# Will this change to a Trainium2 kernel pass its check?

The kernel runs 3 model parts in a row (persimmon, moonl, qwen317) on the 8 cores of one Trainium2 chip. It is written with Tile and Bass and kept as a source tree under src/, which a build step joins into one file. The check builds it, runs it in the instruction-level simulator with the race detector on, and compares the outputs with a reference. The source before the change passes.

## The change

~~~diff
--- a/src/common/places.py
+++ b/src/common/places.py
@@ -19,12 +19,12 @@
     "w_o": (16, *(W + 24 + 16 * a for a in range(4))),
     "w_up": (16, *(W + 88.5 + 16 * m for m in range(2))),
     "w_down": (8, W, W + 8, W + 16, W + 120.5),
-    "h": (24, A), "b_qkv": (1.5, A + 59.5), "bias": (1.5, W + 124.5), "moments": (1 / 32, W + 126), "first_moments": (1 / 32, W + 126.125), "all_moments": (1 / 16, W + 126.25), "b_col": (1, W + 126.5),
+    "h": (24, A), "b_qkv": (1.5, A + 59.5), "bias": (1.5, W + 124.5), "moments": (1 / 32, A + 56.5), "first_moments": (1 / 32, A + 56.625), "all_moments": (1 / 16, A + 56.75), "b_col": (1, A + 57),
     "x": (4, *(W + 88.5 + 4 * i for i in range(6))), "n1": (4, *(W + 112.5 + 4 * i for i in range(3))),
-    "qkT": (6, A + 24), "v": (3, A + 30), "sq": (2, A + 33, A + 35), "qn": (2, A + 37, A + 39), "turned": (1, A + 41, A + 42),
-    "tmp": (2, A + 43, A + 45), "p": (1.5, A + 47, A + 48.5, A + 50), "pT": (1.5, A + 51.5, A + 53, A + 54.5),
+    "qT": (6, A + 24), "kT": (3, A + 30), "v": (3, A + 33), "sq": (2, A + 36), "qn": (2, A + 38, A + 40), "turned": (1, A + 42, A + 43),
+    "tmp": (2, A + 44), "p": (1.5, A + 47, A + 48.5, A + 50), "pT": (1.5, A + 51.5, A + 53, A + 54.5),
     "one": (1 / 32, *(A + 56 + i / 32 for i in range(16))), "mix_out": (3, A + 56.5), "mix_in": (3, A + 59.5),
-    "cs": (0.5, A + 33), "gains": (0.5, A + 35),
+    "cs": (0.5, A + 46), "gains": (0.5, A + 46.5),
     "x1": (8, A + 24), "n2": (4, A + 32), "h2": (3, A + 36), "h2_all": (24, A),
     "hid": (12, A + 39), "relu": (1.5, A + 51, A + 52.5, A + 54), "y0": (4, A + 51),
     "part": (6, A + 56, A + 32), "arrived": (6, *(A + 6 * a for a in range(4))),
@@ -44,7 +44,7 @@
 }
 QWEN = {
     "k_past": (4, W + 106.5, W + 110.5, W + 84, A + 10), "v_past": (16, W),
-    "kT": (8, W + 16, A + 24), "q_w_qkv": (16, W + 60), "q_w_o": (8, W + 76),
+    "q_kT": (8, W + 16, A + 24), "q_w_qkv": (16, W + 60), "q_w_o": (8, W + 76),
     "q_sums": (1 / 32, A + 61), "q_sq": (1, A + 22.5), "q_n": (4, W + 119), "q_hT_own": (0.5, W + 123), "q_hT": (4, W + 24),
     "q_h": (4, W + 31), "q_part": (1, W + 35), "q_arrived": (8, W + 36), "q_y2": (1, W + 44), "q_one": (0.125, W + 45),
     "q_qk": (1, W + 45.125), "q_u": (1, W + 46.125), "q_t": (1, W + 47.125), "q_sq2": (1, W + 48.125), "q_qkv": (0.75, W + 49.125),
--- a/src/persimmon/attention.py
+++ b/src/persimmon/attention.py
@@ -3,16 +3,14 @@
 from src.common.arena import Banks
 from src.common.types import BF, CORES, F32, P
 from src.persimmon import config as c
-from src.persimmon import heads, ln1, qkv
+from src.persimmon import heads, ln1, loads, qkv
 BEHIND, AHEAD = 2, 2
 def scores(ctx, plan, i, h, ring):
     nc, n = ctx.nc, 128 * (i + 1)
-    pair, lo = h // 2, 64 * (h % 2)
-    q = plan.qkT[lo : lo + 64, pair, 128 * i : 128 * i + 128]
     s = ring.next([P, max(n, 512)], F32)
     for a in range(0, n, 512):
         b = min(a + 512, n)
-        nc.tensor.matmul(s[:, a:b], q, plan.qkT[lo : lo + 64, c.PAIRS + pair, a:b], start=True, stop=b < n)
+        nc.tensor.matmul(s[:, a:b], plan.qT[:, h, 128 * i : 128 * i + 128], plan.kT[:, h // 2, a:b], start=True, stop=b < n)
     nc.tensor.matmul(s[:, n - 128 : n], ctx.const.ident[:], ctx.const.mask[:], start=False, stop=True)
     return s
 def turn_p(ctx, i, p, ps_t):
@@ -26,7 +24,8 @@
         ctx.nc.tensor.matmul(out[lo : lo + 64, :], plan.v[:, k, 64 * h : 64 * h + 64], pT[:, k, :], start=k == 0, stop=k == i)
 def run(ctx, plan, begin_next):
     nc = ctx.nc
-    plan.qkT = ctx.tile("qkT", [P, 2 * c.PAIRS, c.TOKENS], BF)
+    plan.qT, plan.kT = ctx.tile("qT", [P, c.MY_HEADS, c.TOKENS], BF), ctx.tile("kT", [P, c.PAIRS, c.TOKENS], BF)
+    nc.vector.memset(plan.qT[:], 0.0)
     plan.v = ctx.tile("v", [P, c.TILES, c.MY_COLS], BF)
     plan.send = ctx.tile("mix_out", [P, CORES, c.PAIRS, c.TILES, 16], BF)
     plan.h = ctx.tile("h", [P, c.KT, c.TOKENS], BF)
@@ -54,6 +53,8 @@
             ln1.transpose(ctx, plan, 0, normed[0], half, early, on)
         ln1.share_moments(ctx, plan)
         order.behind(ctx, ctx.const.widen_first(), plan.own_moments, "DVE takes the moments ahead of the vectors")
+        ctx.stream.hold(plan.moments_arrived)
+        loads.o(ctx, plan)
         qkv.bias_rows(ctx, plan, Banks(ctx, "bias", [6, 7]))
         qkv.scale_weights(ctx, plan)
         for i in range(AHEAD):
--- a/src/persimmon/ln1.py
+++ b/src/persimmon/ln1.py
@@ -12,7 +12,7 @@
     own = ctx.tile("moments", [c.MY_TOKENS, 2], F32)
     plan.own_moments = moments(ctx, plan.x, own)
     plan.moments = ctx.tile("all_moments", [P, c.TILES, 2], F32)
-    exchange.gather(ctx, "moments", plan.moments[:], own[:], "R (i j) f -> S (R j) i f", j=OWN)
+    plan.moments_arrived = exchange.gather(ctx, "moments", plan.moments[:], own[:], "R (i j) f -> S (R j) i f", j=OWN)
 def rows(ctx, plan, i):
     n = ctx.tile("n1", [P, c.WIDTH], BF)
     if i == 0:
--- a/src/persimmon/qkv.py
+++ b/src/persimmon/qkv.py
@@ -31,7 +31,10 @@
         if n % 2:
             nc.tensor.matmul(out[:], self.ctx.const.ones[:], plan.bias[:, lo:hi, :], start=False, stop=True)
 def transpose(ctx, plan, i, rows, ps_t):
-    ps = ps_t.next([P, 4, P], BF)
+    ps, cols = ps_t.next([P, 4, P], BF), slice(128 * i, 128 * i + 128)
     turn.blocks(ctx, ps, rows, 0, 4)
-    evac.copy(ctx, plan.qkT[:, :, 128 * i : 128 * i + 128], ps[:], on="act")
+    evac.copy(ctx, plan.kT[:, :, cols], ps[:, 2:4, :], on="act")
+    for par, on in enumerate(("act", "dve")):
+        half = slice(64 * par, 64 * par + 64)
+        evac.copy(ctx, plan.qT[half, par::2, cols], ps[half, 0:2, :], on=on)
 
--- a/src/qwen317/loads.py
+++ b/src/qwen317/loads.py
@@ -22,7 +22,7 @@
     return k_past
 def turn_keys(ctx, plan, quarter, k_past, ring):
     if quarter == 0:
-        plan.kT = [ctx.tile("kT", [P, 8, c.PAST], BF) for _ in range(2)]
+        plan.kT = [ctx.tile("q_kT", [P, 8, c.PAST], BF) for _ in range(2)]
     for b in range(0, 4, 2):
         ps = ring.next([P, 2, c.PAST], BF)
         for a in range(2):
--- a/src/schedule.py
+++ b/src/schedule.py
@@ -26,7 +26,6 @@
     loads.own_rows(ctx, plan)
     loads.biases(ctx, plan)
     ctx.const.rest(ctx)
-    loads.o(ctx, plan)
     attention.run(ctx, plan, oproj.begin(ctx, plan))
     loads.up(ctx, plan)
     loads.down(ctx, plan)
~~~

## Review

The diff moves many places, splits qkT into a zero-padded qT and a kT, and moves loads.o behind a hold on the gathered moments. The first question is where each tile lies in the arena and which named places share bytes with the moved ones.

~~~text
$ cat -n src/common/places.py | sed -n '1,75p'
1	SBUF_KB = 207.5
2	W, A = 16.5, 145.0
3	def _const(byte, size):
4	    return (size / 1024, byte / 1024)
5	CONST = {
6	    "ident": _const(0, 256), "mask": _const(256, 256), "ones": _const(512, 256), "pick": _const(768, 32),
7	    "vec": _const(800, 480), "eps": (32 / 1024, 1280 / 1024, 1312 / 1024), "own16": _const(1344, 32), "own": _const(1376, 192),
8	    "source": _const(9248, 64), "vec_rows": _const(1632, 256), "vec_raw": _const(1888, 256), "pick_i": _const(2848, 1152),
9	    "stats": (160 / 1024, *((2144 + 160 * i) / 1024 for i in range(4))),
10	    "rows": _const(4000, 4096),
11	    "x_own": _const(8096, 4096),
12	    "q_raw": _const(8096, 1024), "own_row": _const(9120, 64), "head": _const(9184, 32), "head_block": _const(9216, 32),
13	    "table": _const(12192, 3072), "swing": _const(15264, 1536),
14	    "m_turn_k": _const(12192, 512), "m_turn_q": _const(12704, 512), "m_cs": _const(13216, 256),
15	    "q_table": _const(13472, 2048), "of_batch": _const(15520, 1024),
16	}
17	PERSIMMON = {
18	    "w_qkv_in": (24, W + 24), "w_qkv": (24, W),
19	    "w_o": (16, *(W + 24 + 16 * a for a in range(4))),
20	    "w_up": (16, *(W + 88.5 + 16 * m for m in range(2))),
21	    "w_down": (8, W, W + 8, W + 16, W + 120.5),
22	    "h": (24, A), "b_qkv": (1.5, A + 59.5), "bias": (1.5, W + 124.5), "moments": (1 / 32, W + 126), "first_moments": (1 / 32, W + 126.125), "all_moments": (1 / 16, W + 126.25), "b_col": (1, W + 126.5),
23	    "x": (4, *(W + 88.5 + 4 * i for i in range(6))), "n1": (4, *(W + 112.5 + 4 * i for i in range(3))),
24	    "qkT": (6, A + 24), "v": (3, A + 30), "sq": (2, A + 33, A + 35), "qn": (2, A + 37, A + 39), "turned": (1, A + 41, A + 42),
25	    "tmp": (2, A + 43, A + 45), "p": (1.5, A + 47, A + 48.5, A + 50), "pT": (1.5, A + 51.5, A + 53, A + 54.5),
26	    "one": (1 / 32, *(A + 56 + i / 32 for i in range(16))), "mix_out": (3, A + 56.5), "mix_in": (3, A + 59.5),
27	    "cs": (0.5, A + 33), "gains": (0.5, A + 35),
28	    "x1": (8, A + 24), "n2": (4, A + 32), "h2": (3, A + 36), "h2_all": (24, A),
29	    "hid": (12, A + 39), "relu": (1.5, A + 51, A + 52.5, A + 54), "y0": (4, A + 51),
30	    "part": (6, A + 56, A + 32), "arrived": (6, *(A + 6 * a for a in range(4))),
31	}
32	MOONL = {
33	    "m_w_q": (54, W + 24), "m_w_kv": (10.5, W + 78),
34	    "m_w_lift": (18, W + 88.5), "m_w_kT": (9, W + 106.5),
35	    "m_w_o": (12, W, W + 12, A + 39),
36	    "m_w_gu": (24, W + 24), "m_w_down": (12, W + 48),
37	    "m_n1": (3, W + 115.5), "m_h": (2, W + 118.5), "m_lat_own": (1, W + 120.5), "m_lat": (5, A), "m_latT": (5, A + 5),
38	    "m_qT": (2, A + 10), "m_rot": (1.5, A + 12), "m_t1": (3, A + 13.5), "m_t2": (3, W + 121.5), "m_rotT": (1, W + 124.5),
39	    "m_qL": (5.75, A + 32), "m_p": (1.25, A + 56, A + 57.25, A + 58.5), "m_pT": (2, A + 18, A + 20), "m_mixL": (5.75, A + 24),
40	    "m_mixT": (2, A + 30), "m_one": (1 / 32, *(A + 55 + i / 32 for i in range(16))), "m_sq": (1, A + 38),
41	    "m_x3": (6, A + 32), "m_n3": (3, A + 39), "m_h3": (2, A + 42), "m_h3_all": (15, W + 88.5),
42	    "m_hid": (5, A + 44), "m_th": (1.25, A + 10, A + 11.25), "m_gate": (1.25, A + 12.5, A + 13.75),
43	    "m_part": (3, A + 55, A + 58), "m_arrived": (3, A, A + 3, A + 6, A + 16, A + 19), "m_y1": (3, W + 116),
44	}
45	QWEN = {
46	    "k_past": (4, W + 106.5, W + 110.5, W + 84, A + 10), "v_past": (16, W),
47	    "kT": (8, W + 16, A + 24), "q_w_qkv": (16, W + 60), "q_w_o": (8, W + 76),
48	    "q_sums": (1 / 32, A + 61), "q_sq": (1, A + 22.5), "q_n": (4, W + 119), "q_hT_own": (0.5, W + 123), "q_hT": (4, W + 24),
49	    "q_h": (4, W + 31), "q_part": (1, W + 35), "q_arrived": (8, W + 36), "q_y2": (1, W + 44), "q_one": (0.125, W + 45),
50	    "q_qk": (1, W + 45.125), "q_u": (1, W + 46.125), "q_t": (1, W + 47.125), "q_sq2": (1, W + 48.125), "q_qkv": (0.75, W + 49.125),
51	    "q_qm": (1, W + 50), "q_p": (1, W + 51), "q_pT": (1, W + 52), "q_dot": (0.5, W + 53), "q_fresh": (0.0625, W + 53.5),
52	    "q_mix": (0.125, W + 53.625),
53	}
54	PLACES = CONST | PERSIMMON | MOONL | QWEN
~~~

places.py puts moments, first_moments, all_moments and b_col at A+56.5 to A+58, inside mix_out (A+56.5 to A+59.5); cs and gains move to A+46 to A+47, between tmp and p. Hazards: mix_out against moments, w_o against w_qkv_in, the unwritten halves of qT, and a blocked queue. When does attention.py allocate mix_out against those tiles?

~~~text
$ cat -n src/persimmon/attention.py | sed -n '1,80p'
1	from concourse import mybir
2	from src.common import evac, order, softmax, turn
3	from src.common.arena import Banks
4	from src.common.types import BF, CORES, F32, P
5	from src.persimmon import config as c
6	from src.persimmon import heads, ln1, qkv
7	BEHIND, AHEAD = 2, 2
8	def scores(ctx, plan, i, h, ring):
9	    nc, n = ctx.nc, 128 * (i + 1)
10	    pair, lo = h // 2, 64 * (h % 2)
11	    q = plan.qkT[lo : lo + 64, pair, 128 * i : 128 * i + 128]
12	    s = ring.next([P, max(n, 512)], F32)
13	    for a in range(0, n, 512):
14	        b = min(a + 512, n)
15	        nc.tensor.matmul(s[:, a:b], q, plan.qkT[lo : lo + 64, c.PAIRS + pair, a:b], start=True, stop=b < n)
16	    nc.tensor.matmul(s[:, n - 128 : n], ctx.const.ident[:], ctx.const.mask[:], start=False, stop=True)
17	    return s
18	def turn_p(ctx, i, p, ps_t):
19	    ps, pT = ps_t.next([P, c.TILES, P], BF), ctx.tile("pT", [P, c.TILES, P], BF)
20	    turn.blocks(ctx, ps, p, 0, i + 1)
21	    evac.copy(ctx, pT[:, : i + 1, :], ps[:, : i + 1, :], on="act")
22	    return pT
23	def mix(ctx, plan, i, h, pT, out):
24	    lo = 64 * (h % 2)
25	    for k in range(i + 1):
26	        ctx.nc.tensor.matmul(out[lo : lo + 64, :], plan.v[:, k, 64 * h : 64 * h + 64], pT[:, k, :], start=k == 0, stop=k == i)
27	def run(ctx, plan, begin_next):
28	    nc = ctx.nc
29	    plan.qkT = ctx.tile("qkT", [P, 2 * c.PAIRS, c.TOKENS], BF)
30	    plan.v = ctx.tile("v", [P, c.TILES, c.MY_COLS], BF)
31	    plan.send = ctx.tile("mix_out", [P, CORES, c.PAIRS, c.TILES, 16], BF)
32	    plan.h = ctx.tile("h", [P, c.KT, c.TOKENS], BF)
33	    ps_qk, ps_v, ps_t, ps_m = (Banks(ctx, name, [bank]) for name, bank in (("qk", 0), ("v", 1), ("turn", 6), ("mix", 7)))
34	    one_bank, two_banks, ps_ln = Banks(ctx, "s", [2, 3, 4]), Banks(ctx, "s2", [2, 4]), Banks(ctx, "ln1", [5])
35	    early, waiting, turned_p, turned, normed = Banks(ctx, "ln1", [2, 3, 4, 5]), [], [], {}, {}
36	    def turn_next():
37	        i, h, p = waiting.pop(0)
38	        turned_p.append((i, h, turn_p(ctx, i, p, ps_t)))
39	    def mix_next():
40	        i, h, pT = turned_p.pop(0)
41	        if h % 2 == 0:
42	            plan.out = ps_m.next([P, P], F32)
43	        mix(ctx, plan, i, h, pT, plan.out)
44	        if h % 2:
45	            evac.copy(ctx, plan.send[:, :, h // 2, i, :], plan.out[:].rearrange("p (s j) -> p s j", j=16), on="dve")
46	    def after_quarter(project, n):
47	        if n == 1:
48	            turned[project.i] = heads.norm_and_turn(ctx, plan, project.i, project.qk)
49	        if n == 3:
50	            evac.copy(ctx, plan.v[:, project.i, :], project.v[:, 0, :], on="act")
51	    with ctx.tc.manual_schedule(engines={mybir.EngineType.PE}):
52	        normed[0] = ln1.rows(ctx, plan, 0)
53	        for half, on in enumerate(("act", "dve")):
54	            ln1.transpose(ctx, plan, 0, normed[0], half, early, on)
55	        ln1.share_moments(ctx, plan)
56	        order.behind(ctx, ctx.const.widen_first(), plan.own_moments, "DVE takes the moments ahead of the vectors")
57	        qkv.bias_rows(ctx, plan, Banks(ctx, "bias", [6, 7]))
58	        qkv.scale_weights(ctx, plan)
59	        for i in range(AHEAD):
60	            project = qkv.Project(ctx, plan, i, ps_qk, ps_v)
61	            for n in range(4):
62	                project.quarter(n)
63	                if i:
64	                    after_quarter(project, n)
65	            normed[i + 1] = ln1.rows(ctx, plan, i + 1)
66	            if i == 0:
67	                heads.tables(ctx, plan)
68	                for n in range(4):
69	                    after_quarter(project, n)
70	            for half, on in enumerate(("act", "dve")):
71	                ln1.transpose(ctx, plan, i + 1, normed[i + 1], half, early, on)
72	        normed[AHEAD + 1] = ln1.rows(ctx, plan, AHEAD + 1)
73	        for i in range(c.TILES):
74	            qkv.transpose(ctx, plan, i, turned[i], ps_t)
75	            project = qkv.Project(ctx, plan, i + AHEAD, ps_qk, ps_v) if i + AHEAD < c.TILES else None
76	            for h in range(c.MY_HEADS):
77	                n, ahead = 128 * (i + 1), i + AHEAD + 1
78	                s = scores(ctx, plan, i, h, one_bank if n <= 512 else two_banks)
79	                p, one = ctx.tile("p", [P, c.TOKENS], BF), ctx.tile("one", [P, 4], F32)
80	                softmax.rows(ctx, p[:, :n], s[:, :n], one, nc.vector)
~~~

attention.py line 31 allocates mix_out before line 55 allocates moments on the same bytes. This search asks which documents in docs speak of tiles placed at explicit offsets, and of what happens when such tiles overlap.

~~~text
$ grep -rnE 'offset=|overlap' docs
(library or docs, not printed)
~~~

The docs search pointed to 02-tile.md for tiles at explicit offsets. Do the pages order waits by first write or by allocation?

~~~text
$ cat -n docs/trainium-docs/programming-models/02-tile.md | sed -n '44,72p'
(library or docs, not printed)
~~~

Who reads moments and all_moments in ln1.py?

~~~text
$ cat -n src/persimmon/ln1.py | sed -n '1,60p'
1	from src.common import evac, exchange, norms, turn
2	from src.common.types import ALU, BF, F32, OWN, P
3	from src.persimmon import config as c
4	def moments(ctx, x, out):
5	    n, st = x.shape[0], ctx.tile("stats", [P, 40], F32)
6	    per, mv = st[:, 0:24].rearrange("p (a b) -> p a b", b=6), st[:n, 24:26]
7	    norms.moments(ctx, [x[:, 512 * k : 512 * k + 512] for k in range(4)], n, per, mv)
8	    last = ctx.nc.vector.tensor_copy(out[:, 0:1], mv[:, 0:1])
9	    norms.inverse_root(ctx, out[:, 1:2], mv[:, 1:2], c.EPS)
10	    return last
11	def share_moments(ctx, plan):
12	    own = ctx.tile("moments", [c.MY_TOKENS, 2], F32)
13	    plan.own_moments = moments(ctx, plan.x, own)
14	    plan.moments = ctx.tile("all_moments", [P, c.TILES, 2], F32)
15	    exchange.gather(ctx, "moments", plan.moments[:], own[:], "R (i j) f -> S (R j) i f", j=OWN)
16	def rows(ctx, plan, i):
17	    n = ctx.tile("n1", [P, c.WIDTH], BF)
18	    if i == 0:
19	        m = ctx.tile("first_moments", [P, 2], F32)
20	        moments(ctx, plan.xs[0], m)
21	    else:
22	        m = plan.moments[:, i, :]
23	    plan.last_norm = ctx.nc.vector.tensor_scalar(n[:], plan.xs[i][:], m[:, 0:1], m[:, 1:2], ALU.subtract, ALU.mult)
24	    return n
25	def transpose(ctx, plan, i, n, half, ring, on):
26	    ps = ring.next([P, 8, P], BF)
27	    turn.blocks(ctx, ps, n, 8 * half, 8, c.KT)
28	    evac.copy(ctx, plan.h[:, 8 * half : 8 * half + 8, 128 * i : 128 * i + 128], ps[:], on=on)
~~~

On which queue do the loads of loads.py stand, and what does the moved load of w_o need?

~~~text
$ cat -n src/persimmon/loads.py | sed -n '1,60p'
1	import concourse.bass as bass
2	from src.common.stream import small
3	from src.common.types import BF, OWN, P
4	from src.persimmon import config as c
5	def x(ctx, plan, tiles):
6	    for i in tiles:
7	        plan.xs[i] = ctx.tile("x", [P, c.WIDTH], BF)
8	        ctx.stream.load(plan.xs[i][:], ctx.ins["persimmon_x"][128 * i : 128 * i + 128, :])
9	def own_rows(ctx, plan):
10	    pid = ctx.nc.scalar.partition_id()
11	    plan.x = ctx.tile("x_own", [c.MY_TOKENS, c.WIDTH], BF)
12	    for i in range(c.TILES):
13	        small(ctx, plan.x[OWN * i : OWN * i + OWN, :], ctx.ins["persimmon_x"][bass.ds(pid * OWN + 128 * i, OWN), :])
14	def qkv(ctx, plan, names):
15	    if "q" in names:
16	        plan.w_in = ctx.tile("w_qkv_in", [P, 3, c.KT, c.MY_COLS], BF)
17	    for name in names:
18	        view = ctx.ins[f"persimmon_w_{name}"].rearrange("(p k) c -> p k c", p=P)
19	        ctx.stream.load(plan.w_in[:, "qkv".index(name)], view)
20	def biases(ctx, plan):
21	    plan.rows = ctx.tile("rows", [96, c.WIDTH], BF)
22	    plan.b_qkv = ctx.tile("b_qkv", [1, 3, c.MY_COLS], BF)
23	    for n, name in enumerate("qkv"):
24	        small(ctx, plan.b_qkv[:, n, :], ctx.ins[f"persimmon_b_{name}"].unsqueeze(0), "gpsimd")
25	    small(ctx, plan.rows[32:33, :], ctx.ins["persimmon_b_o"].unsqueeze(0), "gpsimd")
26	    small(ctx, plan.rows[64:65, :], ctx.ins["persimmon_b_down"].unsqueeze(0), "gpsimd")
27	def columns(ctx, weight, name, shape, count, order):
28	    tiles = []
29	    for a in range(count):
30	        tile, width = ctx.tile(name, shape, BF), shape[-1]
31	        ctx.stream.rows(tile, ctx.ins[weight][:, width * a : width * a + width], order=order)
32	        tiles.append(tile)
33	    return tiles
34	def o(ctx, plan):
35	    plan.w_o = columns(ctx, "persimmon_w_o", "w_o", [P, c.KT, 512], 4, "(k p) c -> p k c")
36	def up(ctx, plan):
37	    plan.w_up = columns(ctx, "persimmon_w_up", "w_up", [P, c.KT, 512], 2, "(p k) c -> p k c")
38	def down(ctx, plan):
39	    plan.w_down = columns(ctx, "persimmon_w_down", "w_down", [P, c.HT, 512], 4, "(k p) c -> p k c")
~~~

loads.py sends w_o through ctx.stream. What does hold take as argument, and is one pending hold overwritten or added to by another?

~~~text
$ cat -n src/common/stream.py | sed -n '1,70p'
1	from src.common import order
2	from src.common.types import P
3	class Stream:
4	    def __init__(self, ctx):
5	        self.ctx, self.behind = ctx, None
6	    def hold(self, wait):
7	        self.behind = wait
8	    def load(self, out, in_):
9	        dma = self.ctx.nc.sync.dma_start(out=out, in_=in_)
10	        if self.behind is not None:
11	            order.after(self.ctx, dma, self.behind, "the exchange has the DMA engines")
12	        return dma
13	    def rows(self, tile, weight, step=None, order="(p k) c -> p k c"):
14	        view = weight.rearrange(order, p=P)
15	        count = view.shape[1]
16	        for k in range(0, count, step or count):
17	            last = min(k + (step or count), count)
18	            self.load(tile[:, k:last, :], view[:, k:last, :])
19	def small(ctx, out, in_, queue="scalar"):
20	    return getattr(ctx.nc, queue).dma_start(out=out, in_=in_)
~~~

What order of loads and exchanges surrounds attention.run?

~~~text
$ cat -n src/schedule.py | sed -n '1,80p'
1	from src.common import exchange
2	from src.common.arena import Banks
3	from src.moonl import attention as m_attention
4	from src.moonl import config as m
5	from src.moonl import down as m_down
6	from src.moonl import latent
7	from src.moonl import loads as m_loads
8	from src.moonl import oproj as m_oproj
9	from src.moonl import query
10	from src.moonl import up as m_up
11	from src.moonl.plan import Plan as Moonl
12	from src.persimmon import attention, down, heads, ln1, ln2, loads, oproj, up
13	from src.persimmon import config as p
14	from src.persimmon.plan import Plan as Persimmon
15	from src.qwen317 import attention as q_attention
16	from src.qwen317 import heads as q_heads
17	from src.qwen317 import loads as q_loads
18	from src.qwen317 import out, take
19	from src.qwen317.plan import Plan as Qwen
20	def persimmon(ctx, plan, after):
21	    loads.x(ctx, plan, (0,))
22	    loads.qkv(ctx, plan, "qkv")
23	    loads.x(ctx, plan, (1, 2, 3, 4, 5))
24	    ctx.const.first(ctx)
25	    heads.load_tables(ctx, plan)
26	    loads.own_rows(ctx, plan)
27	    loads.biases(ctx, plan)
28	    ctx.const.rest(ctx)
29	    loads.o(ctx, plan)
30	    attention.run(ctx, plan, oproj.begin(ctx, plan))
31	    loads.up(ctx, plan)
32	    loads.down(ctx, plan)
33	    m_loads.tables(ctx, after)
34	    oproj.run(ctx, plan)
35	    ctx.const.blocks(ctx)
36	    ln2.run(ctx, plan)
37	    ctx.stream.hold(plan.hg_arrived)
38	    m_loads.q(ctx, after)
39	    up.run(ctx, plan)
40	    m_loads.lift(ctx, after)
41	    return down.run(ctx, plan, lambda a: moonl_begins(ctx, plan, after, a), lambda a: load_ahead(ctx, plan, after, a))
42	def load_ahead(ctx, before, plan, a):
43	    if a:
44	        ctx.stream.hold(before.sent[a])
45	        m_loads.o(ctx, plan, a - 1)
46	    if a == 1:
47	        m_loads.turn_lift(ctx, plan)
48	def moonl_begins(ctx, before, plan, a):
49	    plan.y0 = before.y
50	    if a < latent.CHUNKS:
51	        latent.squares(ctx, plan, a)
52	    if a == latent.CHUNKS - 1:
53	        latent.norm(ctx, plan)
54	def moonl(ctx, plan, after, finish_before):
55	    latent.turn_own(ctx, plan)
56	    latent.project(ctx, plan)
57	    query.run(ctx, plan)
58	    finish_before()
59	    ctx.stream.hold(plan.lat_arrived)
60	    keys = [q_loads.keys(ctx, quarter) for quarter in range(4)]
61	    m_loads.mlp(ctx, plan)
62	    q_loads.weights(ctx, after)
63	    latent.turn_all(ctx, plan)
64	    m_attention.run(ctx, plan)
65	    m_attention.lift(ctx, plan)
66	    m_oproj.run(ctx, plan)
67	    ring = Banks(ctx, "kT", [2, 3])
68	    for quarter in range(4):
69	        q_loads.turn_keys(ctx, after, quarter, keys[quarter], ring)
70	    ctx.stream.hold(plan.hg_arrived)
71	    q_loads.values(ctx, after)
72	    q_loads.masks(ctx, after)
73	    q_loads.tables(ctx, after)
74	    m_up.run(ctx, plan)
75	    q_loads.gain(ctx, after, plan.hg_arrived)
76	    exchange.publish(ctx, 0, plan.y0[:], p.TILES, plan.hg_arrived)
77	    m_down.run(ctx, plan, lambda a: take.squares(ctx, after, plan.y, a), lambda: take.send(ctx, after, plan.y))
78	def qwen(ctx, before, plan):
79	    out.begin(ctx, plan, before.y)
80	    take.copies(ctx, plan)
~~~

mix_out's first write waits for the last use of tiles written earlier on its bytes (02-tile.md line 48). ln1.py lines 22 and 23 read all_moments for every row tile beyond the first. Open: at which turn is the last ln1.rows issued, against the first evac into plan.send at attention.py line 45?

~~~text
$ cat -n src/persimmon/attention.py | sed -n '73,115p'
73	        for i in range(c.TILES):
74	            qkv.transpose(ctx, plan, i, turned[i], ps_t)
75	            project = qkv.Project(ctx, plan, i + AHEAD, ps_qk, ps_v) if i + AHEAD < c.TILES else None
76	            for h in range(c.MY_HEADS):
77	                n, ahead = 128 * (i + 1), i + AHEAD + 1
78	                s = scores(ctx, plan, i, h, one_bank if n <= 512 else two_banks)
79	                p, one = ctx.tile("p", [P, c.TOKENS], BF), ctx.tile("one", [P, 4], F32)
80	                softmax.rows(ctx, p[:, :n], s[:, :n], one, nc.vector)
81	                waiting.append((i, h, p))
82	                if len(waiting) > BEHIND:
83	                    turn_next()
84	                if project:
85	                    project.quarter(h)
86	                    after_quarter(project, h)
87	                if h < 2 and ahead < c.TILES:
88	                    ln1.transpose(ctx, plan, ahead, normed[ahead], h, ps_ln, "act")
89	                if h == 2 and ahead + 1 < c.TILES:
90	                    normed[ahead + 1] = ln1.rows(ctx, plan, ahead + 1)
91	                if len(turned_p) > (0 if project else 1):
92	                    mix_next()
93	                if i >= c.TILES - 2 and h % 2:
94	                    begin_next.pop(0)()
95	        while waiting or turned_p:
96	            if waiting:
97	                turn_next()
98	            mix_next()
99	        for begin in begin_next:
100	            begin()
~~~

ln1.py lines 11 to 23 show all_moments read through plan.moments. This search asks for TILES, BEHIND, MY_HEADS and other constants, for readers of plan.moments and for the attributes of the plans.

~~~text
$ grep -rnE '^[A-Z_, ]+ = |plan\.moments|last_norm|plan\.send|class Plan|__slots__|\.xs\b|setattr' src/persimmon
src/persimmon/down.py:7:CHUNKS = c.WIDTH // 512
src/persimmon/down.py:8:MIDWAY = 3
src/persimmon/config.py:2:TOKENS, WIDTH, HEADS, HEAD, HIDDEN = 768, 2048, 32, 64, 8192
src/persimmon/config.py:3:ROT = 16
src/persimmon/config.py:4:EPS = 1e-5
src/persimmon/config.py:5:SCALE = 0.125
src/persimmon/config.py:6:TILES = TOKENS // 128
src/persimmon/config.py:7:KT = WIDTH // 128
src/persimmon/config.py:8:MY_HEADS = HEADS // CORES
src/persimmon/config.py:9:PAIRS = MY_HEADS // 2
src/persimmon/config.py:10:MY_COLS = MY_HEADS * HEAD
src/persimmon/config.py:11:MY_TOKENS = TILES * OWN
src/persimmon/config.py:12:MY_HIDDEN = HIDDEN // CORES
src/persimmon/config.py:13:HT = MY_HIDDEN // 128
src/persimmon/config.py:14:EIGHT = ("core_a", "core_b", "hbm")
src/persimmon/config.py:15:SHARDS = {
src/persimmon/ln2.py:6:CHUNKS = (2, 4, 4, 6)
src/persimmon/plan.py:1:class Plan:
src/persimmon/plan.py:3:        self.xs = {}
src/persimmon/up.py:4:GROUPS = ((0, 1, 2), (3,), (4,), (5,), (6,), (7,))
src/persimmon/attention.py:7:BEHIND, AHEAD = 2, 2
src/persimmon/attention.py:31:    plan.send = ctx.tile("mix_out", [P, CORES, c.PAIRS, c.TILES, 16], BF)
src/persimmon/attention.py:45:            evac.copy(ctx, plan.send[:, :, h // 2, i, :], plan.out[:].rearrange("p (s j) -> p s j", j=16), on="dve")
src/persimmon/loads.py:7:        plan.xs[i] = ctx.tile("x", [P, c.WIDTH], BF)
src/persimmon/loads.py:8:        ctx.stream.load(plan.xs[i][:], ctx.ins["persimmon_x"][128 * i : 128 * i + 128, :])
src/persimmon/heads.py:27:        order.behind(ctx, op, plan.last_norm, "DVE takes the norm ahead of the tables")
src/persimmon/ln1.py:14:    plan.moments = ctx.tile("all_moments", [P, c.TILES, 2], F32)
src/persimmon/ln1.py:15:    exchange.gather(ctx, "moments", plan.moments[:], own[:], "R (i j) f -> S (R j) i f", j=OWN)
src/persimmon/ln1.py:20:        moments(ctx, plan.xs[0], m)
src/persimmon/ln1.py:22:        m = plan.moments[:, i, :]
src/persimmon/ln1.py:23:    plan.last_norm = ctx.nc.vector.tensor_scalar(n[:], plan.xs[i][:], m[:, 0:1], m[:, 1:2], ALU.subtract, ALU.mult)
src/persimmon/oproj.py:17:    exchange.scatter(ctx, "mix", got[:], plan.send[:].rearrange("p s a i j -> p s (a i j)"))
~~~

With TILES 6 and MY_HEADS 4, mix_out's first write is issued in turn i=0 at h=3, while ln1.rows(5), the last reader of all_moments, is issued at i=1, h=2: an inversion that weighs heavily. Does oproj.begin, called before run loads w_o, touch plan.w_o at once?

~~~text
$ cat -n src/persimmon/oproj.py | sed -n '1,70p'
1	from src.common import exchange
2	from src.common.arena import Banks
3	from src.common.types import BF, CORES, F32, P
4	from src.persimmon import config as c
5	def begin(ctx, plan):
6	    ring, plan.x1_ps = Banks(ctx, "x1_ps", [0, 1, 2, 3]), []
7	    return [lambda a=a, step=step: _begin(ctx, plan, ring, a, step) for a in range(4) for step in range(2)]
8	def _begin(ctx, plan, ring, a, step):
9	    n, cols = c.MY_TOKENS, slice(512 * a, 512 * a + 512)
10	    if step == 0:
11	        plan.x1_ps.append(ring.next([n, 512], F32))
12	        ctx.nc.tensor.matmul(plan.x1_ps[a][:], ctx.const.ones[32:33, :n], plan.rows[32:33, cols], start=True, stop=False)
13	    else:
14	        ctx.nc.tensor.matmul(plan.x1_ps[a][:], ctx.const.ident[:n, :n], plan.x[:, cols], start=False, stop=False)
15	def run(ctx, plan):
16	    n, got = c.MY_TOKENS, ctx.tile("mix_in", [P, CORES, c.PAIRS * c.MY_TOKENS], BF)
17	    exchange.scatter(ctx, "mix", got[:], plan.send[:].rearrange("p s a i j -> p s (a i j)"))
18	    for a, y in enumerate(plan.x1_ps):
19	        for k in range(c.KT):
20	            mix = got[:, k // c.PAIRS, (k % c.PAIRS) * n : (k % c.PAIRS) * n + n]
21	            ctx.nc.tensor.matmul(y[:], mix, plan.w_o[a][:, k, :], start=False, stop=k == c.KT - 1)
~~~

oproj.begin takes no w_o at once; plan.w_o is read at oproj.py line 21, in oproj.run. The inversion needs the scheduler's rule for a tile whose bytes still have a reader issued later. Which lines in 02-tile.md tell how Tile orders instructions on an engine, and what it calls a deadlock?

~~~text
$ grep -rnE '[Dd]eadlock|manual_schedule|program order|priority' docs/trainium-docs/programming-models/02-tile.md
(library or docs, not printed)
~~~

02-tile.md line 110 says that the default scheduler lets each idle engine take the ready instruction of best priority; line 184 says that inside a manual_schedule region with engines= each listed engine keeps the written order. The mix_out write must wait for ln1.rows(5) on DVE, and 02-tile.md lines 48 and 110 decide the inversion. Does the changed kernel pass the check?

## Verdict

1. The change gives qT and kT separate tiles, moves the moments tiles and b_col into mix_out's bytes, and holds w_o behind the moments.
2. Padding: the memset fills qT, and head 2*pair+par takes the 64 partitions from 64*par. The other half multiplies kT by zero, and the key blocks fill both halves of kT.
3. Heaviest risk: mix_out is first written at i=0, h=3, before ln1.rows(5) at i=1, h=2 reads all_moments. By 02-tile.md lines 48 and 110 the write waits and idle DVE takes a ready instruction; attention.py line 51 fixes PE alone. rows(5) needs x 5, the moments and n1's third slot, which rows(2) leaves before the loop (attention.py lines 70 and 71). No PE work after mix_out stands ahead, so no cycle. The scheduler's Rust code was not seen.
4. w_o: its first write waits for w_qkv_in by address as before. The own rows go by scalar; x loads precede it on sync. oproj.run reads w_o after run, so the hold closes no ring.
5. cs and gains (A+46 to A+47) miss tmp, which ends at A+46, and p, which starts at A+47.

Forecast: passes.

## The check

~~~text
tile_stack_persimmon_moonl_qwen317.py: 42 modules, 1417 lines
Relative error of output 0 in the simulator: 3.826e-03
Relative error of output 1 in the simulator: 5.262e-03
Relative error of output 2 in the simulator: 5.652e-03
1 passed
~~~

## What the pass rests on

The check passed, with relative errors from 3.826e-03 to 5.652e-03. The trace rested most on DVE being free to take ln1.rows(5) ahead of the first write of mix_out. Which name does bass.py use for the vector engine in EngineType, as manual_schedule takes it?

~~~text
$ grep -rnE 'EngineType\.(DVE|Vector)' lib/concourse/bass.py
(nothing)
~~~

bass.py has no line with EngineType.DVE or EngineType.Vector, so the name is not shown yet. Do the pages on Tile name the vector engine in an EngineType expression?

~~~text
$ grep -rnE 'EngineType\.(DVE|Vector)' docs
(nothing)
~~~

The docs hold no such expression either. Does the whole library give the member's name, in a stub of the enumeration or in another expression?

~~~text
$ grep -rnE 'EngineType\.(DVE|Vector)|^ +(DVE|Vector|Activation|Pool)\b *[:=]' lib/concourse
(library or docs, not printed)
~~~

hw_specs.py line 182 gives the vector engine the name EngineType.DVE. Listing DVE at attention.py's manual_schedule takes away its freedom to run ln1.rows(5) ahead of the first write of mix_out. Does the build then find a cycle on the bytes of all_moments?

Safety rests on DVE being outside manual_schedule. The first evac into mix_out is written at i=0, h=3; its bytes are held by all_moments until ln1.rows(5), written at i=1, h=2, has read them. Both run on DVE. A free scheduler takes rows(5) first. With DVE in written order the evac waits for a tile whose last reader stands behind it on the same engine, so the build should report a deadlock on the slot of mix_out.

~~~diff
--- a/src/persimmon/attention.py
+++ b/src/persimmon/attention.py
@@ -47,7 +47,7 @@
             turned[project.i] = heads.norm_and_turn(ctx, plan, project.i, project.qk)
         if n == 3:
             evac.copy(ctx, plan.v[:, project.i, :], project.v[:, 0, :], on="act")
-    with ctx.tc.manual_schedule(engines={mybir.EngineType.PE}):
+    with ctx.tc.manual_schedule(engines={mybir.EngineType.PE, mybir.EngineType.DVE}):
         normed[0] = ln1.rows(ctx, plan, 0)
         for half, on in enumerate(("act", "dve")):
             ln1.transpose(ctx, plan, 0, normed[0], half, early, on)
~~~

The build should stop with a deadlock of Tile's scheduler: a DVE copy waits for the tile slot of mix_out, held by all_moments, and the simulator likely never starts its cores.

~~~text
tile_stack_persimmon_moonl_qwen317.py: 42 modules, 1417 lines
E   concourse.bass_interp.DeadlockException: Deadlock detected!
E   Tile h2_all_1439 (needed by I-1481, InstRemoteDMABroadcastHostgenTriggerAnt from src/common/exchange.py:10) is waiting for a slot of tag 'h2_all_263' of pool 'arena' (bufs=1); live tiles on the bytes of that tag's free slots: h_202.
E   Tile source_3075 (needed by I-3081, InstMemset from src/qwen317/loads.py:42) is waiting for a slot of tag 'source_492' of pool 'arena' (bufs=1); live tiles on the bytes of that tag's free slots: x_own_141.
E   Tile own_row_3076 (needed by I-3085, InstMemset from src/qwen317/loads.py:45) is waiting for a slot of tag 'own_row_493' of pool 'arena' (bufs=1); live tiles on the bytes of that tag's free slots: x_own_141.
E   Tile head_3077 (needed by I-3098, InstMemset from src/qwen317/loads.py:49) is waiting for a slot of tag 'head_494' of pool 'arena' (bufs=1); live tiles on the bytes of that tag's free slots: x_own_141.
E   Tile head_block_3099 (needed by I-3100, InstMemset from src/qwen317/loads.py:52) is waiting for a slot of tag 'head_block_495' of pool 'arena' (bufs=1); live tiles on the bytes of that tag's free slots: x_own_141.
E   Tile q_raw_3140 (needed by I-3141, InstDMACopy from src/common/stream.py:20) is waiting for a slot of tag 'q_raw_504' of pool 'arena' (bufs=1); live tiles on the bytes of that tag's free slots: x_own_141.
E   Tile of_batch_3074 (needed by I-3078, InstMemset from src/qwen317/loads.py:39) is waiting for a slot of tag 'of_batch_491' of pool 'arena' (bufs=1); live tiles on the bytes of that tag's free slots: swing_360.
E   Tile turn_632 (needed by I-634, InstMatmult from src/common/turn.py:9) is waiting for a slot of tag 'turn_101' of pool 'banks' (bufs=1); live tiles on the bytes of that tag's free slots: turn_613.
E   Tile mix_out_201 (needed by I-612, InstTensorCopy from src/common/evac.py:11) is waiting for a slot of tag 'mix_out_25' of pool 'arena' (bufs=1); live tiles on the bytes of that tag's free slots: all_moments_247.
E   Tile w_up_1306 (needed by I-1307, InstDMACopy from src/common/stream.py:9) is waiting for a slot of tag 'w_up_246' of pool 'arena' (bufs=1); live tiles on the bytes of that tag's free slots: n1_584, x_123.
E   Tile w_down_1308 (needed by I-1309, InstDMACopy from src/common/stream.py:9) is waiting for a slot of tag 'w_down_247' of pool 'arena' (bufs=1); live tiles on the bytes of that tag's free slots: w_qkv_304.
E   Tile w_down_1310 (needed by I-1311, InstDMACopy from src/common/stream.py:9) is waiting for a slot of tag 'w_down_248' of pool 'arena' (bufs=1); live tiles on the bytes of that tag's free slots: w_qkv_304.
E   Tile w_down_1312 (needed by I-1313, InstDMACopy from src/common/stream.py:9) is waiting for a slot of tag 'w_down_249' of pool 'arena' (bufs=1); live tiles on the bytes of that tag's free slots: w_qkv_304.
E   Tile m_cs_1318 (needed by I-1323, InstDMACopy from src/common/stream.py:9) is waiting for a slot of tag 'm_cs_253' of pool 'arena' (bufs=1); live tiles on the bytes of that tag's free slots: table_359.
E   If tiles on the same bytes must be live at the same time, give one of them other bytes, for example with offset= or a larger ring window.
Core 0 deadlocked waiting for tile slot h2_all_1439 (space=SB, bytes=3145728, tag=Some("h2_all_263_arena_95")) in I-1481
Core 0 deadlocked waiting for tile slot source_3075 (space=SB, bytes=8192, tag=Some("source_492_arena_95")) in I-3081
Core 0 deadlocked waiting for tile slot own_row_3076 (space=SB, bytes=8192, tag=Some("own_row_493_arena_95")) in I-3085
Core 0 deadlocked waiting for tile slot head_3077 (space=SB, bytes=4096, tag=Some("head_494_arena_95")) in I-3098
Core 0 deadlocked waiting for tile slot head_block_3099 (space=SB, bytes=4096, tag=Some("head_block_495_arena_95")) in I-3100
Core 0 deadlocked waiting for tile slot q_raw_3140 (space=SB, bytes=131072, tag=Some("q_raw_504_arena_95")) in I-3141
Core 0 deadlocked waiting for tile slot q_raw_3140 (space=SB, bytes=131072, tag=Some("q_raw_504_arena_95")) in I-3142
Core 0 deadlocked waiting for tile slot q_raw_3140 (space=SB, bytes=131072, tag=Some("q_raw_504_arena_95")) in I-3143
Core 0 deadlocked waiting for tile slot q_raw_3140 (space=SB, bytes=131072, tag=Some("q_raw_504_arena_95")) in I-3144
Core 0 deadlocked waiting for tile slot q_raw_3140 (space=SB, bytes=131072, tag=Some("q_raw_504_arena_95")) in I-3145
Core 0 deadlocked waiting for tile slot q_raw_3140 (space=SB, bytes=131072, tag=Some("q_raw_504_arena_95")) in I-3146
Core 0 deadlocked waiting for tile slot of_batch_3074 (space=SB, bytes=131072, tag=Some("of_batch_491_arena_95")) in I-3078
Core 0 deadlocked waiting for tile slot turn_632 (space=PSUM, bytes=262144, tag=Some("turn_101_banks_98")) in I-634
Core 0 deadlocked waiting for tile slot mix_out_201 (space=SB, bytes=393216, tag=Some("mix_out_25_arena_95")) in I-612
Core 0 deadlocked waiting for tile slot w_up_1306 (space=SB, bytes=2097152, tag=Some("w_up_246_arena_95")) in I-1307
Core 0 deadlocked waiting for tile slot w_down_1308 (space=SB, bytes=1048576, tag=Some("w_down_247_arena_95")) in I-1309
Core 0 deadlocked waiting for tile slot w_down_1310 (space=SB, bytes=1048576, tag=Some("w_down_248_arena_95")) in I-1311
Core 0 deadlocked waiting for tile slot w_down_1312 (space=SB, bytes=1048576, tag=Some("w_down_249_arena_95")) in I-1313
Core 0 deadlocked waiting for tile slot m_cs_1318 (space=SB, bytes=16384, tag=Some("m_cs_253_arena_95")) in I-1323
(cores stuck: [0]; every core's waits and its program are in check.log)
1 failed
~~~

## Why

In src/common/places.py the change puts all_moments on bytes of mix_out. In src/persimmon/attention.py the first copy into mix_out is written at i=0, h=3; ln1.rows(5), the last reader of all_moments, is written later, at i=1, h=2. Both run on DVE. With manual_schedule listing PE alone, the changed kernel passed. With DVE added, Tile's scheduler stopped the build with a deadlock: mix_out, needed by the copy of src/common/evac.py line 11, waited on the live tile all_moments. That try ordered all DVE work of the region, not this pair alone; the zero fill of qT and the hold on w_o were not tested alone.

With the first write of mix_out written ahead of the last read of all_moments on shared bytes, the build held with PE alone listed and failed with DVE listed too.

Read before the verdict: src/common/places.py:1-75, src/persimmon/attention.py:1-80, docs/trainium-docs/programming-models/02-tile.md:44-72, src/persimmon/ln1.py:1-60, src/persimmon/loads.py:1-60, src/common/stream.py:1-70, src/schedule.py:1-80, src/persimmon/attention.py:73-115, src/persimmon/oproj.py:1-70.
